# Will this change to a Trainium2 kernel pass its check?

The kernel runs 4 model parts in a row (eva02, gmlpl, whispd, pythia410) on the 8 cores of one Trainium2 chip. It is written with Tile and Bass and kept as a source tree under src/, which a build step joins into one file. The check builds it, runs it in the instruction-level simulator with the race detector on, and compares the outputs with a reference. The source before the change passes.

## The change

~~~diff
--- a/src/schedule.py
+++ b/src/schedule.py
@@ -43,6 +43,7 @@
     eva.columns(env, k, e.cols2, w.cols)
     Source(env, w, k, env.fill)
     eload.third(env, e, stream)
+    gload.weights(env, g, stream)
     with meet(env, "a", ea.land[:]) as m:
         eva.attend(env, pa)
         m.scatter(ea.part[:], a=16)
@@ -51,20 +52,20 @@
         eva.attend(env, pb, 3)
         eva.own_rows(env, k, e, "a", pb)
         m.gather(ea.xn[:], SPREAD, a=16)
+    wload.attention_weights(env, w, stream, after=ea.x1)
     with meet(env, "b", eb.land[:]) as m:
         eva.attend(env, pb)
         m.scatter(eb.part[:], a=16)
     with meet(env, "a", ea.st_all[:]) as m:
         eva.gate(env, k, e, "a", idle=4)
         m.gather(ea.st_rows[:], STATS)
-    gload.weights(env, g, stream, after=ea.ht)
+    wload.ffn_weights(env, w, stream, after=ea.ht)
     with meet(env, "b", eb.rows[:]) as m:
         eva.own_rows(env, k, e, "b", 2)
         m.gather(eb.xn[:], SPREAD, a=16)
     with meet(env, "a", ea.land[:]) as m:
         eva.down(env, k, e, "a")
         m.scatter(ea.part[:], a=16)
-    wload.attention_weights(env, w, stream, after=ea.mv)
     eva.gate(env, k, e, "b", [0])
     with meet(env, "a", ga.rows[:], env.y0[0:2]) as m:
         eva.finish(env, k, e, "a", 2, idle=6)
@@ -76,7 +77,6 @@
     with meet(env, "a", ga.st_all[:]) as m:
         gmlp.project_in(env, k, g, "a", main=False, idle=6)
         m.gather(ga.st_rows[:], STATS)
-    wload.ffn_weights(env, w, stream, after=ga.ht)
     wenter.residual_rows(env, w)
     eva.store(env, ea)
     gmlp.project_main(env, k, g, "a")
@@ -91,16 +91,15 @@
     with meet(env, "a", w.xb[:]) as m:
         whisp.enter_rows(env, k, w, g.bout, 0, idle=6)
         m.gather(w.y1[:], whisp.TO_ALL)
-    eva.pieces(env, 2)
+    eva.pieces(env, len(env.fill.left))
     wload.output_weights(env, w, stream, "o")
+    wload.output_weights(env, w, stream, "co")
     gmlp.finish(env, k, g, "a", ea.out, 1)
     with meet(env, "a", w.mg[:], env.y1[0:2]) as m:
         whisp.self_attend(env, k, w)
         m.gather(w.mix[:], STATS)
         m.gather(ga.out[:], TO_DRAM, a=16)
     gmlp.store(env, ga)
-    eva.pieces(env, len(env.fill.left))
-    wload.output_weights(env, w, stream, "co")
     pload.keys(env, q, stream, pcache.CHUNKS)
     pload.attention_weights(env, q, stream)
     eva.norm_hidden(env, k, e, "b")
~~~

## Review

The change moves four weight loads and one group of pieces inside src/schedule.py, and no line of that file has been read yet. What is the order of loads, meets and computations in the first 80 lines of the file before the change?

~~~text
$ cat -n src/schedule.py | sed -n '1,80p'
1	from concourse import mybir
2	from concourse.mybir import dt
3	from src.common.constants import Constants
4	from src.common.env import Env
5	from src.common.exchange import SPREAD, STATS, meet
6	from src.common.stream import Stream
7	from src.common.warm import Fill
8	from src.eva02 import config as ec
9	from src.eva02 import load as eload
10	from src.eva02 import steps as eva
11	from src.eva02.attention import Pipeline
12	from src.eva02.pieces import Pieces as EvaPieces
13	from src.eva02.plan import Plan as EvaPlan
14	from src.gmlpl import config as gc
15	from src.gmlpl import load as gload
16	from src.gmlpl import steps as gmlp
17	from src.gmlpl.pieces import Pieces as GmlpPieces
18	from src.gmlpl.plan import Plan as GmlpPlan
19	from src.pythia410 import cache as pcache
20	from src.pythia410 import config as pc
21	from src.pythia410 import load as pload
22	from src.pythia410 import steps as pythia
23	from src.pythia410.plan import Plan as PythiaPlan
24	from src.whispd import config as wc
25	from src.whispd import enter as wenter
26	from src.whispd import load as wload
27	from src.whispd import steps as whisp
28	from src.whispd.plan import Plan as WhispPlan
29	from src.whispd.source import Source
30	ZONES = (("const", 1792), ("front", 43520), ("main", 22528), ("wave_a", 33920), ("wave_b", 44288), ("side", 58496), ("link", 8192))
31	ORDERED = {mybir.EngineType.PE, mybir.EngineType.Activation, mybir.EngineType.DVE, mybir.EngineType.Pool}
32	TO_DRAM = "R (b a) d -> S b (R a) d"
33	def program(env, k, stream, e, g, w, q):
34	    ea, eb, ga, gb = e.w["a"], e.w["b"], g.w["a"], g.w["b"]
35	    pa, pb = Pipeline(env, e, k, "a", 2), Pipeline(env, e, k, "b", 2)
36	    e.cols2.clear(env)
37	    w.cols.clear(env)
38	    eload.first(env, e, stream)
39	    wload.mask(env, w)
40	    eload.second(env, e, stream)
41	    wload.source(env, w, stream)
42	    eva.project(env, k, e)
43	    eva.columns(env, k, e.cols2, w.cols)
44	    Source(env, w, k, env.fill)
45	    eload.third(env, e, stream)
46	    with meet(env, "a", ea.land[:]) as m:
47	        eva.attend(env, pa)
48	        m.scatter(ea.part[:], a=16)
49	    k.select(env)
50	    with meet(env, "a", ea.rows[:]) as m:
51	        eva.attend(env, pb, 3)
52	        eva.own_rows(env, k, e, "a", pb)
53	        m.gather(ea.xn[:], SPREAD, a=16)
54	    with meet(env, "b", eb.land[:]) as m:
55	        eva.attend(env, pb)
56	        m.scatter(eb.part[:], a=16)
57	    with meet(env, "a", ea.st_all[:]) as m:
58	        eva.gate(env, k, e, "a", idle=4)
59	        m.gather(ea.st_rows[:], STATS)
60	    gload.weights(env, g, stream, after=ea.ht)
61	    with meet(env, "b", eb.rows[:]) as m:
62	        eva.own_rows(env, k, e, "b", 2)
63	        m.gather(eb.xn[:], SPREAD, a=16)
64	    with meet(env, "a", ea.land[:]) as m:
65	        eva.down(env, k, e, "a")
66	        m.scatter(ea.part[:], a=16)
67	    wload.attention_weights(env, w, stream, after=ea.mv)
68	    eva.gate(env, k, e, "b", [0])
69	    with meet(env, "a", ga.rows[:], env.y0[0:2]) as m:
70	        eva.finish(env, k, e, "a", 2, idle=6)
71	        gmlp.norm_rows(env, g, "a", ea.out)
72	        m.gather(ga.xn[:], SPREAD, a=16)
73	        m.gather(ea.out[:], TO_DRAM, a=16)
74	    eva.gate(env, k, e, "b", [1])
75	    gmlp.ahead(env, k, g)
76	    with meet(env, "a", ga.st_all[:]) as m:
77	        gmlp.project_in(env, k, g, "a", main=False, idle=6)
78	        m.gather(ga.st_rows[:], STATS)
79	    wload.ffn_weights(env, w, stream, after=ga.ht)
80	    wenter.residual_rows(env, w)
~~~

Lines 33 to 80 of src/schedule.py show the calls but no body of a load. How does src/common/stream.py issue a load, on which queue, and what does the after argument make it wait for?

~~~text
$ cat -n src/common/stream.py | sed -n '1,80p'
1	RING = 12
2	class Stream:
3	    def __init__(self, env, ring=RING):
4	        self.env = env
5	        self.sems = [env.tc.alloc_semaphore(f"load_{i}") for i in range(ring)]
6	        self.next = 0
7	        self.queues = {"sp": env.nc.sync, "act": env.nc.scalar}
8	    def load(self, *groups, queue="sp", after=None):
9	        issue = self.queues[queue]
10	        done = {}
11	        with self.env.tc.tile_critical(name="load", done=done):
12	            if after is not None:
13	                issue.keepalive_nop([issue.lower_ap(after[:])])
14	            for group in groups:
15	                sem = self.sems[self.next % len(self.sems)]
16	                self.next += 1
17	                count = 0
18	                for _, out, src in group:
19	                    issue.dma_start(out=out, in_=src).then_inc(sem, 16)
20	                    count += 16
21	                done[(sem, count)] = list({id(t): t[:] for t, _, _ in group}.values())
22	                if after is not None:
23	                    done[(sem, count)].append(after[:])
24	                    after = None
~~~

Stream.load rotates over 12 semaphores, holds the SP queue with a keepalive_nop on after, and lets tile_critical track counts. Hazards to settle: an after tile read before it is written, two groups in flight on one semaphore, new weights placed over live tiles, SP blocked in a cycle, pieces out of order. Where does src/whispd/plan.py place the tiles that the moved wload loads write?

~~~text
$ cat -n src/whispd/plan.py | sed -n '1,80p'
1	from src.common.arena import BF16, F32
2	from src.common.columns import Columns
3	from src.common.norm import NormBuffers
4	from src.whispd import config as c
5	class Plan:
6	    def __init__(self, env, k):
7	        a, s = env.arena, env.src
8	        t = a["side"].take
9	        self.wckv = t("w_wckv", [128, c.KT, 2, c.COLS])
10	        self.wqkv = t("w_wqkv", [128, c.KT, 3, c.COLS])
11	        env.whisp_kept = a["side"].at
12	        self.wcq = t("w_wcq", [128, c.KT, c.COLS])
13	        self.wup = t("w_wup", [128, c.KT, c.FF])
14	        self.wdown = t("w_wdown", [128, c.FK, c.D])
15	        self.ckt = [t(f"w_ckt{g}", [n, c.SRC]) for g, (_, n) in enumerate(c.GROUPS)]
16	        self.cv = t("w_cv", [128, c.ST, c.COLS])
17	        self.bv = t("w_bv", [1, 2, c.COLS])
18	        self.brow = [t(f"w_brow{i}", [1, c.D]) for i in range(3)]
19	        self.mask = t("w_mask", [c.T, c.T])
20	        self.pay = t("w_pay", [c.T, c.PAY], F32)
21	        at = a["side"].at
22	        self.pd = t("w_pd", [c.T, c.D])
23	        self.y2own = t("w_y2own", [c.OWN, c.D])
24	        a["side"].rewind(at)
25	        self.hi = t("w_hi", [c.T, c.D])
26	        self.lo = t("w_lo", [c.T, c.D])
27	        at = env.whisp_outputs = a["side"].at
28	        self.mem = t("w_mem", [128, c.ST, c.D])
29	        self.memt = t("w_memt", [128, c.KT, c.SRC])
30	        end = a["side"].at
31	        a["side"].rewind(at)
32	        self.wo = t("w_wo", [128, c.KT, c.D])
33	        self.wco = t("w_wco", [128, c.KT, c.D])
34	        assert a["side"].at == end
35	        self.hid = t("w_hid", [128, c.FK, c.T])
36	        self.land = t("w_land", [c.T, 1, c.D])
37	        vec = [(n, s("whispd_" + n), 128) for n in ("g_a", "b_a", "g_c", "b_c", "g_m", "b_m", "b_up")]
38	        for n in ("b_q", "b_k", "b_cq", "b_ck"):
39	            vec += [(f"{n}{g}", env.ins["whispd_" + n][x:x + m], m) for g, (x, m) in enumerate(c.GROUPS)]
40	        self.cols = Columns(env, a["side"], "w", 6, vec)
41	        self.tokens(env, k)
42	    def tokens(self, env, k):
43	        zone = env.arena["main"]
44	        zone.rewind(env.main_free)
45	        t = zone.take
46	        at = zone.at
47	        self.mix = t("w_mix", [c.HALF, c.COLS])
48	        zone.rewind(at)
49	        self.pays = t("w_pays", [c.OWN, 8, c.PAY], F32)
50	        zone.rewind(at)
51	        self.x0 = t("w_x0", [c.OWN, c.D])
52	        self.y1 = t("w_y1", [c.OWN, c.D])
53	        self.xn2 = t("w_xn2", [c.OWN, c.D])
54	        at = zone.at
55	        self.y = t("w_y", [c.T, c.D])
56	        env.whisp_y = at, zone.at
57	        zone.rewind(at)
58	        self.xb = t("w_xb", [c.T, c.D])
59	        self.xn = t("w_xn", [c.T, c.D])
60	        self.ln = [NormBuffers(zone, f"w_ln{i}", n, c.D, k.power) for i, n in enumerate((c.T, c.T, c.OWN))]
61	        self.ht = t("w_ht", [128, c.KT, c.T])
62	        self.q = [t(f"w_q{g}", [n, c.T]) for g, (_, n) in enumerate(c.GROUPS)]
63	        self.kt = [t(f"w_kt{g}", [n, c.T]) for g, (_, n) in enumerate(c.GROUPS)]
64	        self.v = t("w_v", [c.T, c.COLS])
65	        self.neg = t("w_neg", [c.T, c.HEADS], F32)
66	        self.sum = t("w_sum", [c.T, c.HEADS], F32)
67	        self.p = t("w_p", [c.HALF, c.HEADS, c.T])
68	        self.pt = t("w_pt", [c.T, c.HEADS, c.HALF])
69	        self.mixt = t("w_mixt", [128, c.KT, c.T])
70	        self.cmixt = t("w_cmixt", [128, c.KT, c.OWN])
71	        self.oh = t("w_oh", [c.OWN, c.D])
72	        self.ol = t("w_ol", [c.OWN, c.D])
73	        self.fm = t("w_fm", [c.OWN, 4, 24], F32)
74	        zone = env.arena["wave_a"]
75	        t, start = zone.take, env.block_diagonal
76	        zone.rewind(start)
77	        self.mg = t("w_mg", [c.HALF, 8, c.COLS])
78	        zone.rewind(start)
79	        self.cp = [t(f"w_cp{h}", [c.T, c.SRC]) for h in range(2)]
80	        zone.rewind(start)
~~~

Stream.load in src/common/stream.py shows the ring and the after wait, but placement is not shown there. Where does src/gmlpl/plan.py place the weight tiles that gload.weights writes?

~~~text
$ cat -n src/gmlpl/plan.py | sed -n '1,80p'
1	from concourse import bass
2	from src.common.arena import BF16, F32
3	from src.common.columns import Columns
4	from src.common.norm import NormBuffers, STATS
5	from src.gmlpl import config as c
6	class Plan:
7	    def __init__(self, env, k):
8	        a, s = env.arena, env.src
9	        t = a["front"].take
10	        env.gmlp_weights = a["front"].at
11	        self.win = t("g_win", [128, c.KT, 2, c.CH])
12	        self.wout = t("g_wout", [128, c.CK, c.D])
13	        self.wpos = t("g_wpos", [128, c.TILES, c.TOKENS])
14	        self.wt = t("g_wt", [128, c.TILES, c.TOKENS])
15	        self.gs = t("g_gs", [128, c.CH])
16	        self.bs = t("g_bs", [128, c.CH])
17	        self.v = [t(f"g_v{i}", [128, c.CH]) for i in range(c.TILES)]
18	        t = a["link"].take
19	        self.bv = t("g_bv", [1, c.CH])
20	        self.bpos = t("g_bpos", [1, c.TOKENS])
21	        self.bout = t("g_bout", [1, c.D])
22	        me = env.rank_on(env.nc.sync)
23	        vec = [(n, s("gmlpl_" + n + "0"), 128) for n in ("g_a", "b_a")]
24	        vec += [("b_u", env.ins["gmlpl_b_in0"][bass.ds(me * c.CH, c.CH)], 128)]
25	        self.cols = Columns(env, a["link"], "g", 6, vec)
26	        for w in c.WAVES:
27	            a["wave_" + w].rewind()
28	        self.w = {w: Wave(env, a["wave_" + w], k, w) for w in c.WAVES}
29	        self.part3 = a["wave_a"].take("g_part3", [96, c.D])
30	class Wave:
31	    def __init__(self, env, zone, k, w):
32	        t, n = zone.take, len(c.WAVES[w])
33	        self.name, self.tiles, self.n = w, c.WAVES[w], n
34	        self.tokens = slice(self.tiles[0] * 128, self.tiles[-1] * 128 + 128)
35	        self.part = t(f"g_part_{w}", [128, n, c.D])
36	        self.xn = t(f"g_xn_{w}", [c.OWN, c.D])
37	        self.out = t(f"g_out_{w}", [c.OWN, c.D])
38	        self.ln = NormBuffers(zone, f"g_ln_{w}", c.OWN, c.D, k.power)
39	        self.rows = t(f"g_rows_{w}", [128, n, c.D])
40	        self.ht = t(f"g_ht_{w}", [128, c.KT, n * 128])
41	        self.land = t(f"g_land_{w}", [128, n, c.D])
42	        self.u = t(f"g_u_{w}", [128, c.CK, n * 128])
43	        self.vst = t(f"g_vst_{w}", [128, n, STATS], F32)
44	        self.st_rows = t(f"g_str_{w}", [n * STATS, 128], F32)
45	        self.st_all = t(f"g_sta_{w}", [n * STATS, 8, 128], F32)
46	        self.mv = t(f"g_mv_{w}", [128, n, 2], F32)
~~~

Lines 60, 67 and 79 of src/schedule.py wait after ea.ht, ea.mv and ga.ht; their placement is not shown there. Where does src/eva02/plan.py place ea.x1, ea.ht, ea.mv and the attention tiles that live in the earlier phase?

~~~text
$ cat -n src/eva02/plan.py | sed -n '1,80p'
1	from src.common.arena import BF16, F32
2	from src.common.columns import Columns
3	from src.common.norm import NormBuffers, STATS
4	from src.eva02 import config as c
5	class Plan:
6	    def __init__(self, env, k):
7	        a, s = env.arena, env.src
8	        t = a["front"].take
9	        self.x = [t(f"e_x{i}", [128, c.D]) for i in range(c.SLOTS)]
10	        self.xn = [t(f"e_xn{i}", [128, c.D]) for i in range(c.SLOTS)]
11	        self.ht = t("e_ht", [128, c.KT, c.TOKENS])
12	        self.wk, self.wq, self.wv = (t(f"e_w{n}", [128, c.KT, c.COLS]) for n in "kqv")
13	        self.cs = t("e_cs", [128, 2, c.SLOTS, 32])
14	        self.csx = t("e_csx", [128, 2, c.SLOTS, 128])
15	        self.raw = t("e_rawk", [128, c.TOKENS])
16	        self.ln1 = [NormBuffers(a["front"], f"e_ln1_{i}", 128, c.D, k.power) for i in range(c.SLOTS)]
17	        a["front"].rewind()
18	        self.wgu = t("e_wgu", [128, c.KT, 2, c.FF])
19	        self.wdown = t("e_wdown", [c.FFW, c.FFK, c.D])
20	        t = a["main"].take
21	        self.brow = [None, t("e_brow1", [1, c.D])]
22	        self.bgu = t("e_bgu", [1, 2, c.FF])
23	        self.silu = [t(f"e_silu{i}", [128, c.FF]) for i in range(2)]
24	        vec = [(n, s("eva02_" + n), 128) for n in ("g_m", "b_m")] + [(n, s("eva02_" + n), c.FFW) for n in ("g_hid", "b_hid")]
25	        self.cols2 = Columns(env, a["main"], "e2", 6, vec)
26	        env.main_free = a["main"].at
27	        self.brow[0] = t("e_brow0", [1, c.D])
28	        self.cos = t("e_cos", [128, c.TOKENS])
29	        self.sin = t("e_sin", [128, c.TOKENS])
30	        self.rot = t("e_rot", [128, 128])
31	        self.turnsin = [t("e_turnsin0", [128, c.TOKENS]), t("e_turnsin1", [128, 384])]
32	        self.bq8 = t("e_bq8", [128, 1], F32)
33	        self.kk = t("e_kk", [128, c.TOKENS])
34	        self.v = t("e_v", [128, c.SLOTS, c.COLS])
35	        self.neg = [t(f"e_neg{i}", [128, 1], F32) for i in range(2)]
36	        self.sum = [t(f"e_sum{i}", [128, 1], F32) for i in range(2)]
37	        self.p = [t(f"e_p{i}", [128, c.TOKENS]) for i in range(2)]
38	        self.pt = [t(f"e_pt{i}", [128, c.TOKENS]) for i in range(2)]
39	        self.wo = t("e_wo", [128, c.D])
40	        self.w = {w: Wave(env, a["wave_" + w], k, w) for w in c.WAVES}
41	        self.cols = Columns(env, a["main"], "e", 2, [(n, s("eva02_" + n), 128) for n in ("g_a", "b_a", "b_q", "b_k", "b_v")])
42	class Wave:
43	    def __init__(self, env, zone, k, w):
44	        t, n, own = zone.take, len(c.WAVES[w]), c.own_rows(w)
45	        self.name, self.slots, self.own, self.n = w, c.WAVES[w], own, n
46	        self.land = t(f"e_land_{w}", [128, n, c.D])
47	        self.rows = t(f"e_rows_{w}", [128, n, c.D])
48	        self.ht = t(f"e_ht2_{w}", [128, c.KT, n * 128])
49	        self.part = t(f"e_part_{w}", [128, n, c.D])
50	        self.raw = t(f"e_raw_{w}", [128, n * 128])
51	        self.q = t(f"e_q_{w}", [128, n * 128])
52	        self.mixt = t(f"e_mixt_{w}", [128, n * 128])
53	        self.xo = t(f"e_xo_{w}", [own, c.D])
54	        self.x1 = t(f"e_x1_{w}", [own, c.D], F32)
55	        self.xn = t(f"e_xn2_{w}", [own, c.D])
56	        self.ln = NormBuffers(zone, f"e_ln2_{w}", own, c.D, k.power)
57	        self.hid = t(f"e_hid_{w}", [128, n, c.FF])
58	        self.hst = t(f"e_hst_{w}", [128, n, STATS], F32)
59	        self.st_rows = t(f"e_str_{w}", [n * STATS, 128], F32)
60	        self.st_all = t(f"e_sta_{w}", [n * STATS, 8, 128], F32)
61	        self.mv = t(f"e_mv_{w}", [128, n, 2], F32)
62	        self.hidt = t(f"e_hidt_{w}", [c.FFW, c.FFK, n * 128])
63	        self.out = env.arena["link"].take(f"e_out_{w}", [own, c.D])
~~~

The plans show overlays in zones front, side and main: after the rewind in src/eva02/plan.py line 17, e_wgu, e_wdown and then the gmlp tiles are laid from the start of zone front, where the tiles from e_x on were placed first, and w_wo with w_wco lies over w_mem and w_memt. The change puts all pieces still left before the w.wo load, and line 44 of src/schedule.py gives env.fill to Source from src/whispd/source.py. Which of w_mem, w_memt and w_wckv does each piece read, and in which order do they stand against the new w_wo and w_wco loads?

~~~text
$ cat -n src/whispd/source.py | sed -n '1,60p'
1	from concourse.mybir import ActivationFunctionType as Act
2	from src.common.section import wait
3	from src.common.warm import BANK
4	from src.whispd import config as c
5	class Source:
6	    def __init__(self, env, p, k, fill):
7	        self.env, self.nc, self.p, self.k = env, env.nc, p, k
8	        for kt in range(c.KT):
9	            fill.add(lambda s, kt=kt: self.turn(s, kt))
10	        for g in range(len(c.GROUPS)):
11	            for h in range(2):
12	                fill.add(lambda s, g=g, h=h: self.keys(s, g, h))
13	        for i in range(c.ST):
14	            fill.add(lambda s, i=i: self.values(s, i))
15	    def turn(self, s, kt):
16	        nc, p = self.nc, self.p
17	        ps = self.env.arena.bank16(BANK, c.SRC)
18	        for i in range(c.ST):
19	            tr = nc.tensor.transpose(ps[:, i * 128:(i + 1) * 128], p.mem[:, i, kt * 128:(kt + 1) * 128], self.k.ident[:])
20	        t = s.pe(tr)
21	        wait(nc.scalar, t)
22	        u = s.act(nc.scalar.copy(p.memt[:, kt, :], ps))
23	        s.keep(t, p.mem, self.k.ident)
24	        s.keep(u, p.memt)
25	        return u
26	    def keys(self, s, g, h):
27	        nc, p, (x, m) = self.nc, self.p, c.GROUPS[g]
28	        ps, cols = self.env.arena.bank(BANK, 384, m), slice(h * 384, (h + 1) * 384)
29	        for kt in range(c.KT):
30	            mm = nc.tensor.matmul(ps, lhsT=p.wckv[:, kt, 0, x:x + m], rhs=p.memt[:, kt, cols], start=kt == 0, stop=kt == c.KT - 1)
31	        t = s.pe(mm)
32	        wait(nc.scalar, t)
33	        u = s.act(nc.scalar.activation(out=p.ckt[g][:, cols], in_=ps, func=Act.Identity, bias=p.cols(f"b_ck{g}")))
34	        s.keep(t, p.wckv, p.memt)
35	        s.keep(u, p.ckt[g], p.cols.cols)
36	        return u
37	    def values(self, s, i):
38	        nc, p = self.nc, self.p
39	        ps = self.env.arena.bank(BANK, c.COLS)
40	        nc.tensor.matmul(ps, lhsT=self.k.ones[:], rhs=p.bv[:, 1, :], start=True, stop=False)
41	        for kt in range(c.KT):
42	            mm = nc.tensor.matmul(ps, lhsT=p.memt[:, kt, i * 128:(i + 1) * 128], rhs=p.wckv[:, kt, 1, :], start=False, stop=kt == c.KT - 1)
43	        t = s.pe(mm)
44	        wait(nc.scalar, t)
45	        u = s.act(nc.scalar.copy(p.cv[:, i, :], ps))
46	        s.keep(t, p.memt, p.wckv, self.k.ones, p.bv)
47	        s.keep(u, p.cv)
48	        return u
~~~

Source.turn, keys and values read w_mem or w_memt, run on bank 7 and keep their tiles. src/eva02/steps.py holds the eva02 steps that schedule.py calls; ea.x1 and ea.ht are tiles of the new after arguments. At which point of the program is each written, and is x1 written before the new line that names it?

~~~text
$ cat -n src/eva02/steps.py | sed -n '1,80p'
1	from concourse.mybir import ActivationFunctionType as Act
2	from src.common import shared_stats
3	from src.common.rows import turn_slots
4	from src.common.section import Section, wait
5	from src.common.warm import prime, warm
6	from src.eva02 import config as c
7	from src.eva02 import ffn, front, own
8	def project(env, k, p):
9	    pairs, a = env.arena.pairs, env.arena
10	    w, wb = p.w["a"], p.w["b"]
11	    with Section(env, "eva_front") as s:
12	        tabs = front.Tables(env, s, p, k)
13	        warm(env, s, k, 10)
14	        normed = front.norm(env, s, p, {1: tabs.expand, 2: tabs.columns})
15	        ready = front.turn(env, s, p, k, normed, tabs.done)
16	        raw, qraw = front.keys_queries(env, s, p, w, ready)
17	        kr = front.Rotation(env, s, p, p.raw[:], p.kk[:], slice(0, c.TOKENS), a.pair(2, front.HALF), p.turnsin[0][:])
18	        qa = front.Rotation(env, s, p, w.raw[:], w.q[:], slice(0, 256), a.bank(3, 256), p.turnsin[1][:, :256])
19	        qb = front.Rotation(env, s, p, wb.raw[:], wb.q[:], slice(256, 640), a.bank(1, 384), p.turnsin[0][:, :384])
20	        qa.swap(qraw, ready)
21	        kr.swap(raw, ready)
22	        qbraw = front.queries(env, s, p, wb, 0, raw, None)
23	        kr.cosine(raw, on_pool=True)
24	        qa.cosine(qraw)
25	        qa.sine()
26	        kr.sine()
27	        qa.add()
28	        kr.add()
29	        vdone = front.values(env, s, p, None, ready)
30	        qb.swap(qbraw)
31	        qb.cosine(qbraw)
32	        qb.sine(kr.done)
33	        qb.add()
34	        s.keep(kr.done, p.raw, p.kk)
35	        s.keep(qa.done, w.raw, w.q)
36	        s.keep(qb.done, wb.raw, wb.q)
37	        s.keep(s.now("pe"), p.ht, p.wk, p.wq, p.wv, p.rot, k.ident)
38	        s.keep(vdone, p.v, pairs[3], pairs[4])
39	        s.keep([qb.read, qbraw], pairs[0])
40	        s.keep([qa.read, qraw], pairs[1])
41	        s.keep(kr.read, pairs[2])
42	        s.keep(qb.done, *p.turnsin, p.cos, p.sin, p.cols.cols)
43	        s.keep(vdone, p.cols.cols, p.bq8)
44	def columns(env, k, *sets):
45	    with Section(env, "columns") as s:
46	        free = None
47	        for cols in sets:
48	            wait(env.nc.tensor, free)
49	            free = cols.turn(env, k.ident, s)
50	            s.keep(free, cols.cols, env.arena.pairs[3])
51	def pieces(env, n):
52	    if n:
53	        with Section(env, "pieces") as s:
54	            env.fill.put(s, n)
55	def attend(env, pipe, rounds=None):
56	    with Section(env, "eva_attend") as s:
57	        pipe.use(s)
58	        pipe.run(rounds) if rounds else pipe.finish()
59	def own_rows(env, k, p, wave, pair, idle=0):
60	    with Section(env, f"eva_own_{wave}") as s:
61	        warm(env, s, k, idle)
62	        own.after_attention(env, s, p, k, p.w[wave], pair if isinstance(pair, int) else pair.take()[0])
63	def gate(env, k, p, wave, slots=None, idle=0):
64	    w, pairs = p.w[wave], env.arena.pairs
65	    slots = range(w.n) if slots is None else slots
66	    with Section(env, f"eva_gate_{wave}") as s:
67	        warm(env, s, k, idle)
68	        ready = None
69	        if 0 in slots:
70	            ready = turn_slots(env, s, k, w.rows, w.ht, (4, 5, 6), p.cols2, "g_m", "b_m", (1, 3, 5))
71	            s.keep(ready[-3:], pairs[2], pairs[3])
72	            s.keep(ready, p.cols2.cols)
73	        prime(env, s, k, Act.Silu)
74	        used = {}
75	        for i in slots:
76	            used[i] = ffn.gate_slot(env, s, p, k, w, i, i % 2, ready if i == slots[0] else None, used.get(i - 2, [None])[0])
77	        if w.n - 1 in slots:
78	            t = shared_stats.turn_out(env, s, k, w.hst, w.st_rows, 6, used[w.n - 1][1], ready)
79	            s.keep(t, pairs[3])
80	def down(env, k, p, wave, slots=None, idle=0):
~~~

Stream.load relies on tile_critical with a done dictionary, and no line read shows what that guards. The ring of 12 semaphores turns over, so the reuse rule matters. Which pages in docs explain tile_critical, done entries, tiles left out of done and semaphores reused by a later section?

~~~text
$ grep -rnE 'tile_critical|done=|keepalive' docs
(library or docs, not printed)
~~~

In src/eva02/steps.py the front tiles e_x, e_xn, e_cs, e_csx and e_ln1 are not in the keeps of project. Which keeps does src/eva02/front.py give them, and does each follow the last reader?

~~~text
$ cat -n src/eva02/front.py | sed -n '1,80p'
1	from concourse.mybir import AluOpType as Alu
2	from concourse.mybir import ActivationFunctionType as Act
3	from src.common.norm import row_apply, row_stats
4	from src.common.section import wait
5	from src.common.warm import warm
6	from src.eva02 import config as c
7	ON_ACT = (1, 3, 5)
8	HALF = c.TOKENS // 2
9	def norm(env, s, p, beside):
10	    nc, out = env.nc, []
11	    for i in range(c.SLOTS):
12	        buf = p.ln1[i]
13	        t = row_stats(env, s, buf, p.x[i][:], c.EPS)
14	        if i < c.SLOTS - 1:
15	            wait(nc.vector, buf.aggregated)
16	            u = s.dve(nc.vector.tensor_scalar(out=buf.mv[:, 0:1], in0=buf.mv[:, 0:1], scalar1=-1.0, scalar2=None, op0=Alu.mult))
17	            wait(nc.gpsimd, t, u)
18	            t = s.pool(nc.gpsimd.tensor_tensor(out=buf.mv[:, 0:1], in0=buf.mv[:, 0:1], in1=buf.mv[:, 1:2], op=Alu.mult))
19	            wait(nc.scalar, t)
20	            out.append(s.act(nc.scalar.activation(out=p.xn[i][:], in_=p.x[i][:], func=Act.Identity, scale=buf.mv[:, 1:2], bias=buf.mv[:, 0:1])))
21	            s.keep(out[-1], buf.mv)
22	        else:
23	            out.append(row_apply(env, s, buf, p.xn[i][:], p.x[i][:], t))
24	        if i in beside:
25	            beside[i]()
26	    return out
27	class Tables:
28	    def __init__(self, env, s, p, k):
29	        self.env, self.s, self.p, self.k, self.done = env, s, p, k, []
30	    def expand(self):
31	        nc, p, s = self.env.nc, self.p, self.s
32	        for i in range(2):
33	            for two in range(2):
34	                dst = p.csx[:, i].rearrange("p s (h e two) -> p s h e two", h=c.HEADS, two=2)[:, :, :, :, two]
35	                src = p.cs[:, i].unsqueeze(2).to_broadcast([128, c.SLOTS, c.HEADS, 32])
36	                t = s.pool(nc.gpsimd.tensor_copy(dst, src))
37	            wait(nc.tensor, t)
38	            ps = self.env.arena.bank16(i, c.TOKENS)
39	            for slot in range(c.SLOTS):
40	                tr = nc.tensor.transpose(ps[:, slot * 128:(slot + 1) * 128], p.csx[:, i, c.ORDER[slot], :], self.k.ident[:])
41	            u = s.pe(tr)
42	            wait(nc.scalar, u)
43	            self.done.append(s.act(nc.scalar.copy((p.cos, p.sin)[i][:], ps)))
44	        s.keep(t, p.cs)
45	        s.keep(u, p.csx)
46	    def columns(self):
47	        nc, p, s = self.env.nc, self.p, self.s
48	        ct = p.cols.turn(self.env, self.k.ident, s)
49	        wait(nc.vector, ct)
50	        self.bq8 = s.dve(nc.vector.tensor_scalar(out=p.bq8[:], in0=p.cols("b_q"), scalar1=0.125, scalar2=None, op0=Alu.mult))
51	        pairs = p.rot[:].rearrange("p (e two) -> p e two", two=2)
52	        ident = self.k.ident[:].rearrange("p (e two) -> p e two", two=2)
53	        nc.vector.tensor_scalar_mul(pairs[:, :, 0], ident[:, :, 1], -1.0)
54	        self.done.append(s.dve(nc.vector.tensor_copy(pairs[:, :, 1], ident[:, :, 0])))
55	def turn(env, s, p, k, normed, banks_free):
56	    nc, a = env.nc, env.arena
57	    turned = [None] * c.KT
58	    def block(kt, i):
59	        tr = nc.tensor.transpose(a.bank16(kt, c.TOKENS)[:, i * 128:(i + 1) * 128], p.xn[i][:, kt * 128:(kt + 1) * 128], k.ident[:])
60	        if i == c.SLOTS - 1:
61	            turned[kt] = s.pe(tr)
62	    for i in range(c.SLOTS):
63	        wait(nc.tensor, normed[i], banks_free if i == 0 else None)
64	        for kt in range(c.KT - 1):
65	            block(kt, i)
66	        if i < c.SLOTS - 1:
67	            warm(env, s, k, 3)
68	    for i in range(c.SLOTS):
69	        block(c.KT - 1, i)
70	    ready = []
71	    for kt in range(c.KT):
72	        ps, g, b = a.bank16(kt, c.TOKENS), p.cols("g_a", kt), p.cols("b_a", kt)
73	        if kt in ON_ACT:
74	            wait(nc.scalar, turned[kt], banks_free)
75	            ready.append(s.act(nc.scalar.activation(out=p.ht[:, kt, :], in_=ps, func=Act.Identity, scale=g, bias=b)))
76	        else:
77	            wait(nc.vector, turned[kt])
78	            ready.append(s.dve(nc.vector.tensor_scalar(out=p.ht[:, kt, :], in0=ps, scalar1=g, scalar2=b, op0=Alu.mult, op1=Alu.add)))
79	    s.keep(turned[-1], *p.x, *p.xn)
80	    return ready
~~~

front.py keeps e_x, e_xn, e_cs, e_csx, and the docs grep pointed to programming-models/02-tile.md lines 118 to 170. How do the rules there treat a semaphore reused while an earlier done value has not been waited on?

~~~text
$ cat -n docs/trainium-docs/programming-models/02-tile.md | sed -n '116,166p'
(library or docs, not printed)
~~~

By 02-tile.md, with done=, an increment that the body makes on this core to a listed semaphore is held until the count of the section before is complete (line 157), and an instruction behind the section that depends on what its body does with a listed tile is made to wait for the value listed with that tile (line 153); so ring reuse in order is covered. After the move gload.weights precedes all three attend calls: which lines of src/eva02 still read e_ht, e_xn, e_wq, e_wv, e_wk, e_cs, e_csx, e_raw or e_ln1?

~~~text
$ grep -rnE '\b(p|self\.p|e)\.(x|xn|ht|wk|wq|wv|cs|csx|raw|ln1)\b|front\.' src/eva02
src/eva02/front.py:12:        buf = p.ln1[i]
src/eva02/front.py:13:        t = row_stats(env, s, buf, p.x[i][:], c.EPS)
src/eva02/front.py:20:            out.append(s.act(nc.scalar.activation(out=p.xn[i][:], in_=p.x[i][:], func=Act.Identity, scale=buf.mv[:, 1:2], bias=buf.mv[:, 0:1])))
src/eva02/front.py:23:            out.append(row_apply(env, s, buf, p.xn[i][:], p.x[i][:], t))
src/eva02/front.py:34:                dst = p.csx[:, i].rearrange("p s (h e two) -> p s h e two", h=c.HEADS, two=2)[:, :, :, :, two]
src/eva02/front.py:35:                src = p.cs[:, i].unsqueeze(2).to_broadcast([128, c.SLOTS, c.HEADS, 32])
src/eva02/front.py:40:                tr = nc.tensor.transpose(ps[:, slot * 128:(slot + 1) * 128], p.csx[:, i, c.ORDER[slot], :], self.k.ident[:])
src/eva02/front.py:44:        s.keep(t, p.cs)
src/eva02/front.py:45:        s.keep(u, p.csx)
src/eva02/front.py:59:        tr = nc.tensor.transpose(a.bank16(kt, c.TOKENS)[:, i * 128:(i + 1) * 128], p.xn[i][:, kt * 128:(kt + 1) * 128], k.ident[:])
src/eva02/front.py:75:            ready.append(s.act(nc.scalar.activation(out=p.ht[:, kt, :], in_=ps, func=Act.Identity, scale=g, bias=b)))
src/eva02/front.py:78:            ready.append(s.dve(nc.vector.tensor_scalar(out=p.ht[:, kt, :], in0=ps, scalar1=g, scalar2=b, op0=Alu.mult, op1=Alu.add)))
src/eva02/front.py:79:    s.keep(turned[-1], *p.x, *p.xn)
src/eva02/front.py:88:            mm = nc.tensor.matmul(ps[:, h, :], lhsT=p.wk[:, kt, :], rhs=p.ht[:, kt, h * HALF:(h + 1) * HALF], start=kt == 0, stop=kt == c.KT - 1)
src/eva02/front.py:91:        mm = nc.tensor.matmul(pq, lhsT=p.wq[:, kt, :], rhs=p.ht[:, kt, t0:t0 + w.n * 128], start=kt == 0, stop=kt == c.KT - 1)
src/eva02/front.py:93:    raw = s.act(nc.scalar.activation(out=p.raw[:].rearrange("p (h n) -> p h n", h=2), in_=ps, func=Act.Identity, bias=p.cols("b_k")))
src/eva02/front.py:131:        mm = nc.tensor.matmul(ps, lhsT=p.wq[:, kt, :], rhs=p.ht[:, kt, t0:t0 + n], start=kt == 0, stop=kt == c.KT - 1)
src/eva02/front.py:140:            mm = nc.tensor.matmul(ps, lhsT=p.ht[:, kt, i * 128:(i + 1) * 128], rhs=p.wv[:, kt, :], start=kt == 0, stop=kt == c.KT - 1)
src/eva02/steps.py:12:        tabs = front.Tables(env, s, p, k)
src/eva02/steps.py:14:        normed = front.norm(env, s, p, {1: tabs.expand, 2: tabs.columns})
src/eva02/steps.py:15:        ready = front.turn(env, s, p, k, normed, tabs.done)
src/eva02/steps.py:16:        raw, qraw = front.keys_queries(env, s, p, w, ready)
src/eva02/steps.py:17:        kr = front.Rotation(env, s, p, p.raw[:], p.kk[:], slice(0, c.TOKENS), a.pair(2, front.HALF), p.turnsin[0][:])
src/eva02/steps.py:18:        qa = front.Rotation(env, s, p, w.raw[:], w.q[:], slice(0, 256), a.bank(3, 256), p.turnsin[1][:, :256])
src/eva02/steps.py:19:        qb = front.Rotation(env, s, p, wb.raw[:], wb.q[:], slice(256, 640), a.bank(1, 384), p.turnsin[0][:, :384])
src/eva02/steps.py:22:        qbraw = front.queries(env, s, p, wb, 0, raw, None)
src/eva02/steps.py:29:        vdone = front.values(env, s, p, None, ready)
src/eva02/steps.py:34:        s.keep(kr.done, p.raw, p.kk)
src/eva02/steps.py:37:        s.keep(s.now("pe"), p.ht, p.wk, p.wq, p.wv, p.rot, k.ident)
src/eva02/load.py:7:    w = {n: [(t, t[:], by_k(s("eva02_w_" + n)))] for t, n in ((p.wk, "k"), (p.wq, "q"), (p.wv, "v"))}
src/eva02/load.py:8:    tables = [(p.cs, p.cs[:, i], s("eva02_" + n).rearrange("(s p) e -> p s e", p=128)) for i, n in enumerate(("cos", "sin"))]
src/eva02/load.py:9:    stream.load(*[[(p.x[i], p.x[i][:], x[tile * 128:(tile + 1) * 128, :])] for i, tile in enumerate(c.ORDER)], w["v"])
~~~

The grep over src/eva02 put each use of those front tiles in front.py, load.py or project, and no hit lies in attention.py. The new after tile of wload.attention_weights is ea.x1, whose writer was not shown in src/eva02/steps.py; line 62 there calls own.after_attention. Does src/eva02/own.py write x1 once and keep it at a tick that follows the write?

~~~text
$ cat -n src/eva02/own.py | sed -n '1,60p'
1	from concourse.mybir import AluOpType as Alu
2	from src.common.norm import row_apply, row_stats
3	from src.common.own import sum_rows
4	from src.common.section import wait
5	from src.common.warm import warm
6	from src.eva02 import config as c
7	def halves(t):
8	    return t.rearrange("p (h n) -> p h n", h=2)
9	def after_attention(env, s, p, k, w, pair, free=None):
10	    nc = env.nc
11	    ps = env.arena.pair(pair, 512, w.own)
12	    ticks = sum_rows(env, s, k, ps, w.land, w.own, w.n, 16, bias=p.brow[0][:], residual=w.xo, free=free)
13	    s.keep(ticks[-1], w.land, w.xo, p.brow[0], k.picks[16][0], k.ident, k.ones)
14	    warm(env, s, k, 6)
15	    t = row_stats(env, s, w.ln, [(ps[:, h, :], ticks[h]) for h in range(2)], c.EPS)
16	    for h in range(2):
17	        wait(nc.scalar, w.ln.read[h])
18	        copied = s.act(nc.scalar.copy(w.x1[:, h * 512:(h + 1) * 512], ps[:, h, :]))
19	    done = row_apply(env, s, w.ln, w.xn[:], w.x1[:], [t, copied])
20	    s.keep(copied, env.arena.pairs[pair])
21	    s.keep(done, w.xn, w.x1)
22	    return done, copied
23	def after_ffn(env, s, p, k, w, pair, free=None):
24	    nc = env.nc
25	    ps = env.arena.pair(pair, 512, w.own)
26	    ticks = sum_rows(env, s, k, ps, w.land, w.own, w.n, 16, bias=p.brow[1][:], free=free)
27	    s.keep(ticks[-1], w.land, p.brow[1], k.picks[16][0], k.ones)
28	    warm(env, s, k, 8)
29	    out = []
30	    for h in range(2):
31	        wait(nc.vector, ticks[h])
32	        out.append(s.dve(nc.vector.tensor_tensor(out=halves(w.out[:])[:, h, :], in0=ps[:, h, :], in1=halves(w.x1[:])[:, h, :], op=Alu.add)))
33	    s.keep(out[-1], w.x1, w.out, env.arena.pairs[pair])
34	    return out
~~~

The lines showed x1 copied on the scalar engine and kept at done in src/eva02/own.py. The engine under the collective, the front offsets and the body of row_stats stay unread. Does the changed kernel pass the check?

## Verdict

1. The change issues gload.weights before all three attend calls with no after, the whispd attention and FFN weights after ea.x1 and ea.ht, and every Source piece before w_wo.
2. Front overlay: g_ tiles lie after e_wdown over old e_ tiles; after=ea.ht once delayed them. What is left is the order at the edges of the sections: there Tile orders accesses to tensors that alloc_sbuf_tensor_at placed on shared bytes under different names, and later code that depends on a section's use of a listed tile waits for its done value (02-tile.md 153-154): x and xn at front.py 79, cs and csx at 44-45, raw at steps.py 34, ht, wk, wq and wv at 37. The grep of src/eva02 shows no use of these after project.
3. Ring: the relative order of the loads is unchanged, so each load keeps its semaphores. An increment that a body makes on this core to a semaphore listed in done= waits for the previous section's count (line 157).
4. New after tile: own.py 18-21 writes x1, then keeps it at done, before the new load. The load lists x1 in done, so a later overwrite waits. ea.ht is written by gate before line 60.
5. Side: w_wqkv, w_wcq, w_wup and w_wdown have no earlier owner in whispd/plan.py; the pythia loads stay behind.
6. Pieces: turn reads mem, keys and values read memt, all kept; wo and wco are loaded afterwards.
7. SP blocking: waits point at earlier work. The collective's engine is unread, so this stays open, likely harmless. Keeps for e_ln1 in row_stats are also unread. The heaviest risk, step 2, comes out ordered.

Forecast: passes.

## The check

~~~text
tile_stack_eva02_gmlpl_whispd_pythia410.py: 50 modules, 2447 lines
Relative error of output 0 in the simulator: 5.332e-03
Relative error of output 1 in the simulator: 6.440e-03
Relative error of output 2 in the simulator: 7.941e-03
Relative error of output 3 in the simulator: 8.376e-03
1 passed
~~~

## What the pass rests on

The kernel passed with the gmlp loads placed before attention, which leaves the keep at line 37 of src/eva02/steps.py as the likely decisive order. Which PE readers of e_ht, e_wq and e_wv come after keys_queries in front.py, and which ticks do they mark?

~~~text
$ cat -n src/eva02/front.py | sed -n '80,150p'
80	    return ready
81	def keys_queries(env, s, p, w, ready):
82	    nc, a = env.nc, env.arena
83	    ps, pq = a.pair(0, HALF), a.bank(2, w.n * 128)
84	    t0 = w.slots[0] * 128
85	    for kt in range(c.KT):
86	        wait(nc.tensor, ready[:3], ready[kt])
87	        for h in range(2):
88	            mm = nc.tensor.matmul(ps[:, h, :], lhsT=p.wk[:, kt, :], rhs=p.ht[:, kt, h * HALF:(h + 1) * HALF], start=kt == 0, stop=kt == c.KT - 1)
89	        if kt == c.KT - 1:
90	            t = s.pe(mm)
91	        mm = nc.tensor.matmul(pq, lhsT=p.wq[:, kt, :], rhs=p.ht[:, kt, t0:t0 + w.n * 128], start=kt == 0, stop=kt == c.KT - 1)
92	    wait(nc.scalar, t)
93	    raw = s.act(nc.scalar.activation(out=p.raw[:].rearrange("p (h n) -> p h n", h=2), in_=ps, func=Act.Identity, bias=p.cols("b_k")))
94	    wait(nc.vector, s.pe(mm))
95	    qraw = s.dve(nc.vector.tensor_scalar(out=w.raw[:], in0=pq, scalar1=p.cols("b_q"), scalar2=0.125, op0=Alu.add, op1=Alu.mult))
96	    return raw, qraw
97	class Rotation:
98	    def __init__(self, env, s, p, src, dst, cols, ps, tmp):
99	        self.env, self.s, self.p, self.src, self.dst, self.cols, self.ps, self.tmp = env, s, p, src, dst, cols, ps, tmp
100	        self.two = len(ps.shape) == 3
101	    def view(self, t):
102	        return t.rearrange("p (h n) -> p h n", h=2) if self.two else t
103	    def swap(self, raw, free=None):
104	        nc = self.env.nc
105	        wait(nc.tensor, raw, free)
106	        if self.two:
107	            for h in range(2):
108	                mm = nc.tensor.matmul(self.ps[:, h, :], lhsT=self.p.rot[:], rhs=self.src[:, h * HALF:(h + 1) * HALF], start=True, stop=True)
109	        else:
110	            mm = nc.tensor.matmul(self.ps, lhsT=self.p.rot[:], rhs=self.src, start=True, stop=True)
111	        self.swapped = self.s.pe(mm)
112	    def cosine(self, raw, on_pool=False):
113	        nc = self.env.nc
114	        engine, mark = (nc.gpsimd, self.s.pool) if on_pool else (nc.vector, self.s.dve)
115	        wait(engine, raw)
116	        self.first = mark(engine.tensor_tensor(out=self.dst, in0=self.src, in1=self.p.cos[:, self.cols], op=Alu.mult))
117	    def sine(self, before=None):
118	        nc = self.env.nc
119	        wait(nc.vector, self.swapped, before)
120	        self.read = self.s.dve(nc.vector.tensor_tensor(out=self.view(self.tmp), in0=self.ps, in1=self.view(self.p.sin[:, self.cols]), op=Alu.mult))
121	    def add(self):
122	        wait(self.env.nc.vector, self.first, self.read)
123	        self.done = self.s.dve(self.env.nc.vector.tensor_tensor(out=self.dst, in0=self.dst, in1=self.tmp, op=Alu.add))
124	        return self.done
125	def queries(env, s, p, w, bank, free, ready):
126	    nc = env.nc
127	    t0, n = w.slots[0] * 128, w.n * 128
128	    ps = env.arena.bank(bank, n)
129	    wait(nc.tensor, free, ready)
130	    for kt in range(c.KT):
131	        mm = nc.tensor.matmul(ps, lhsT=p.wq[:, kt, :], rhs=p.ht[:, kt, t0:t0 + n], start=kt == 0, stop=kt == c.KT - 1)
132	    wait(nc.scalar, s.pe(mm))
133	    return s.act(nc.scalar.activation(out=w.raw[:], in_=ps, func=Act.Identity, scale=0.125, bias=p.bq8[:]))
134	def values(env, s, p, free, ready):
135	    nc, a = env.nc, env.arena
136	    wait(nc.tensor, free, ready)
137	    for i in range(c.SLOTS):
138	        ps = a.bank(6 + i // 4, 512)[:, (i % 4) * 128:(i % 4 + 1) * 128]
139	        for kt in range(c.KT):
140	            mm = nc.tensor.matmul(ps, lhsT=p.ht[:, kt, i * 128:(i + 1) * 128], rhs=p.wv[:, kt, :], start=kt == 0, stop=kt == c.KT - 1)
141	        if i == 3:
142	            t = s.pe(mm)
143	    wait(nc.scalar, t)
144	    a1 = s.act(nc.scalar.copy(p.v[:, 0:4, :].rearrange("p i e -> p (i e)"), a.bank(6)))
145	    wait(nc.scalar, s.pe(mm))
146	    return s.act(nc.scalar.copy(p.v[:, 4, :], a.bank(7, 128)))
~~~

The overlap of g_win and g_wpos with e_ht and e_wq was left without offsets because the widths of eva02 stand in its config, which was not printed. Which values does the config of eva02 set for D, KT, COLS, SLOTS, FF, FFW and FFK?

~~~text
$ grep -rnE = src/eva02/config.py
1:ORDER = (1, 2, 3, 4, 0)
2:SLOTS = len(ORDER)
3:TOKENS = 128 * SLOTS
4:D = 1024
5:KT = D // 128
6:HEADS = 2
7:HD = 64
8:COLS = HEADS * HD
9:FF = 336
10:FFK, FFW = 3, 112
11:EPS = 1e-6
12:WAVES = {"a": (0, 1), "b": (2, 3, 4)}
13:ALL8 = ("core_a", "core_b", "hbm")
14:SHARDS = {
~~~

The lines showed queries reading e_wq and e_ht and values reading e_ht after keys_queries. With D 1024 and FF 336, e_wgu takes 10752 bytes and e_wdown 6144, so g_win starts at front offset 16896 and runs to 26112, across e_ht at 20480 to 30720. Does the check fail once e_ht, e_wk and e_wq count as finished at the keys_queries tick?

The keep of e_ht, e_wk and e_wq at the last PE tick of project makes the loads of g_win and g_wpos wait until the PE has finished reading the bytes below them. The old after=ea.ht held these loads much longer. With the three tiles declared finished at the PE tick right after keys_queries, Tile lets the SP loads start while queries still reads e_wq and e_ht and values still reads e_ht. No wait then orders those matmuls before the DMA writes, so a data race should be reported.

~~~diff
--- a/src/eva02/steps.py
+++ b/src/eva02/steps.py
@@ -14,6 +14,7 @@
         normed = front.norm(env, s, p, {1: tabs.expand, 2: tabs.columns})
         ready = front.turn(env, s, p, k, normed, tabs.done)
         raw, qraw = front.keys_queries(env, s, p, w, ready)
+        s.keep(s.now("pe"), p.ht, p.wk, p.wq)
         kr = front.Rotation(env, s, p, p.raw[:], p.kk[:], slice(0, c.TOKENS), a.pair(2, front.HALF), p.turnsin[0][:])
         qa = front.Rotation(env, s, p, w.raw[:], w.q[:], slice(0, 256), a.bank(3, 256), p.turnsin[1][:, :256])
         qb = front.Rotation(env, s, p, wb.raw[:], wb.q[:], slice(256, 640), a.bank(1, 384), p.turnsin[0][:, :384])
@@ -34,7 +35,7 @@
         s.keep(kr.done, p.raw, p.kk)
         s.keep(qa.done, w.raw, w.q)
         s.keep(qb.done, wb.raw, wb.q)
-        s.keep(s.now("pe"), p.ht, p.wk, p.wq, p.wv, p.rot, k.ident)
+        s.keep(s.now("pe"), p.wv, p.rot, k.ident)
         s.keep(vdone, p.v, pairs[3], pairs[4])
         s.keep([qb.read, qbraw], pairs[0])
         s.keep([qa.read, qraw], pairs[1])
~~~

The build should succeed, and the race detector should stop the run with RaceCondition between a PE matmul that reads e_ht or e_wq in queries or values and the DMA write of g_wpos, g_win or g_wout.

~~~text
tile_stack_eva02_gmlpl_whispd_pythia410.py: 50 modules, 2448 lines
E   concourse.bass_interp.WorkerRaceCondition: Worker process crashed during simulation: 1 (exit code 1), 2 (exit code 1), 3 (exit code 1), 4 (exit code 1), 5 (exit code 1), 6 (exit code 1), 7 (exit code 1), 8 (exit code 1)
E   Worker 1 raised bass_rust.RaceCondition: Single-core race (core 0)
E   WRITE(timed_kernel/g_wpos_211) without proper synchronization with prior op READ(timed_kernel/e_wq_128) which is PE instruction #101, but this WRITE is only synchronized with PE instructions through #97. The current op is SDMA packets on HWDGE queue of SP (qSPDynamicHW) engines 0,1,2,3,4,5,6,7,8,9,10,11,12,13,14,15 (#43 on engine 0).
E   Prior Instruction I-675 :  PE Matmult wait:S[line_act]>=10 out=[dt.float32@banks0_set:[[1024, 128], [1, 384]]] in=[dt.bfloat16@timed_kernel/e_ht_126_set+256:[[5120, 128], [1, 384]], dt.bfloat16@timed_kernel/e_wq_128_set:[[1024, 128], [1, 128]]] start_tensor_calc=True stop_tensor_calc=False tile_size=(128, 128) tile_position=(0, 0)  layer=timed_kernel
E   Current Instruction I-805 :  SP DMACopy wait:S[line_pe]>=18 out=[dt.bfloat16@timed_kernel/g_wpos_211_set:[[2048, 128], [512, 4], [1, 512]]] in=[dt.bfloat16@gmlpl_w_pos0_set:[[512, 128], [65536, 4], [1, 512]]] queue=qSPDynamicHW mode=Copy oob_is_err=True cce_op=AluOpType.bypass single_packet=False ant_dge_precooked=True  update:S[load_7]+=16 layer=timed_kernel
E   Prior READ AP: PhysicalAccessPattern(ap=[[1024, 128], [1, 128]], offset=0, dtype=dt.bfloat16, dynamic_ap_info=None, memref='timed_kernel/e_wq_128', memsetref='timed_kernel/e_wq_128_set', shape_register=None, bass_ap=None)
E   Current WRITE AP: PhysicalAccessPattern(ap=[[2048, 128], [512, 4], [1, 512]], offset=0, dtype=dt.bfloat16, dynamic_ap_info=None, memref='timed_kernel/g_wpos_211', memsetref='timed_kernel/g_wpos_211_set', shape_register=None, bass_ap=None)
E   Shadow view of prior READ:224
E   Shadow view of current WRITE:458
E   Prior Instruction Traceback:
E     File "test_sim_stack_eva02_gmlpl_whispd_pythia410.py", line 1161, in test_tile_stack_eva02_gmlpl_whispd_pythia410
E       _rtest()
E     File "test_sim_stack_eva02_gmlpl_whispd_pythia410.py", line 867, in test_tile_stack_eva02_gmlpl_whispd_pythia410
E       _ret = tile_stack_eva02_gmlpl_whispd_pythia410_kernel(tc, ins, outs)
E     File "src/main.py:9, in tile_stack_eva02_gmlpl_whispd_pythia410_kernel
E       schedule__run(tc, ins, outs)
E     File "src/schedule.py:170, in schedule__run
E       schedule__program(env, k, stream, e, g, w, q)
E     File "src/schedule.py:42, in schedule__program
E       eva02_steps__project(env, k, e)
E     File "src/eva02/steps.py:23, in eva02_steps__project
E       qbraw = eva02_front__queries(env, s, p, wb, 0, raw, None)
E     File "src/eva02/front.py:131, in eva02_front__queries
E       mm = nc.tensor.matmul(ps, lhsT=p.wq[:, kt, :], rhs=p.ht[:, kt, t0:t0 + n], start=kt == 0, stop=kt == eva02_config__KT - 1)
E   Current Instruction Traceback:
E     File "test_sim_stack_eva02_gmlpl_whispd_pythia410.py", line 1161, in test_tile_stack_eva02_gmlpl_whispd_pythia410
E       _rtest()
E     File "test_sim_stack_eva02_gmlpl_whispd_pythia410.py", line 867, in test_tile_stack_eva02_gmlpl_whispd_pythia410
E       _ret = tile_stack_eva02_gmlpl_whispd_pythia410_kernel(tc, ins, outs)
E     File "src/main.py:9, in tile_stack_eva02_gmlpl_whispd_pythia410_kernel
E       schedule__run(tc, ins, outs)
E     File "src/schedule.py:170, in schedule__run
E       schedule__program(env, k, stream, e, g, w, q)
E     File "src/schedule.py:46, in schedule__program
E       gmlpl_load__weights(env, g, stream)
E     File "src/gmlpl/load.py:7, in gmlpl_load__weights
E       stream.load([(p.wpos, p.wpos[:], s("gmlpl_w_pos0").rearrange("(i p) n -> p i n", p=128))], win, after=after)
E     File "src/common/stream.py:19, in load
E       issue.dma_start(out=out, in_=src).then_inc(sem, 16)
E   caused by RuntimeError: in instruction I-805: OpDebugInfo(OpDebugInfoData { op_name: None, tensorizer_id: None, filename: Some("tile_stack_eva02_gmlpl_whispd_pythia410.py"), lineno: Some(287), bass_funcname: Some("common_stream__Stream.load"), kernel_name: Some("test_tile_stack_eva02_gmlpl_whispd_pythia410:timed_kernel"), 
E   (The other workers' errors are in this exception's `raised`, and on stderr.)
1 failed
~~~

## Why

In the changed kernel, gload.weights stands before all three attend calls and has no after tile. The SP load of g_wpos writes bytes in zone front that e_wq held. In src/eva02/steps.py, project keeps e_ht, e_wk and e_wq at its last PE tick, behind the matmuls of queries and values, and that kernel passed. With the three kept right after keys_queries instead, worker 1 raised RaceCondition: the g_wpos write, waiting for line_pe >= 18, was not ordered after a queries matmul reading e_wq. The printed race concerns e_wq; the runs do not isolate e_ht, the load semaphores, the new after tiles or the moved pieces. In the versions that passed, these three tiles were kept at a tick behind their last matmul in project; the version that kept them ahead of queries and values raced.

Read before the verdict: src/schedule.py:1-80, src/common/stream.py:1-80, src/whispd/plan.py:1-80, src/gmlpl/plan.py:1-80, src/eva02/plan.py:1-80, src/whispd/source.py:1-60, src/eva02/steps.py:1-80, src/eva02/front.py:1-80, docs/trainium-docs/programming-models/02-tile.md:116-166, src/eva02/own.py:1-60.
